# Will this change to a Trainium2 kernel pass its check?

The kernel runs 3 model parts in a row (glmedge, zamba, falcon3) on the 8 cores of one Trainium2 chip. It is written with Tile and Bass and kept as a source tree under src/, which a build step joins into one file. The check builds it, runs it in the instruction-level simulator with the race detector on, and compares the outputs with a reference. The source before the change passes.

## The change

~~~diff
--- a/src/common/exchange.py
+++ b/src/common/exchange.py
@@ -4,8 +4,8 @@
 RING_A, RING_B = Place("ring_a", 0, 4128, 3), Place("ring_b", 0, 4128, 3)
 SMALL = Place("small_x", 0)
 GROUP = [list(range(CORES))]
-LANES = 15
-OPEN = 2
+LANES = 16
+OPEN = 3
 LATENCY = 10500
 def sums(view):
     return view[..., OWN:ROW].bitcast(F32)
@@ -32,19 +32,25 @@
         return self.lanes[buffer]
     def left(self, key):
         return max(0, self.due[key] - self.loom.clock)
-    def _send(self, key, dst, src, **how):
-        self.due[key] = self.loom.clock + LATENCY
-        lane, own = self.lane_of(key), self.cc.sems[-1 - self.sent % (OPEN + 1)]
+    def begin(self):
         self.sent += 1
-        inc = self.cc.remote_dma_broadcast_einops(words(dst), words(src), remote_sem=lane, local_sem=own, **how)
-        self.cc.wait_inc(lane, inc, acquire=[dst])
-        self.open.append((own, src))
+        return self.cc.sems[-1 - self.sent % (OPEN + 1)]
+    def end(self, own, inc, src):
+        self.open.append((own, inc, src))
         self.close(OPEN)
     def close(self, count=0):
         while len(self.open) > count:
-            own, src = self.open.pop(0)
-            inc = self.nc.gpsimd.remote_dma_broadcast_local_sem_inc
+            own, inc, src = self.open.pop(0)
             self.cc.wait_inc(own, inc, acquire_for_writing=[src], block_collective=True)
+    def let_go(self, tile):
+        while any(src.tensor.name == tile[:].tensor.name for _, _, src in self.open):
+            self.close(len(self.open) - 1)
+    def _send(self, key, dst, src, **how):
+        self.due[key] = self.loom.clock + LATENCY
+        lane, own = self.lane_of(key), self.begin()
+        inc = self.cc.remote_dma_broadcast_einops(words(dst), words(src), remote_sem=lane, local_sem=own, **how)
+        self.cc.wait_inc(lane, inc, acquire=[dst])
+        self.end(own, self.nc.gpsimd.remote_dma_broadcast_local_sem_inc, src)
     def gather(self, key, dst, src):
         self._send(key, dst, src, repeat="R p f -> S p R f")
     def scatter(self, key, dst, src):
--- a/src/common/kernel.py
+++ b/src/common/kernel.py
@@ -21,7 +21,7 @@
         self.loom.stream = Side(self.stream.flow(), 1e9)
         self.vectors = Vectors(self)
         self.early_rank, self.rank = (self.root.rank_on(engine) for engine in (self.nc.gpsimd, self.nc.sync))
-        self.partials = 1
+        self.partials = []
     def of(self, layer):
         return {name.removeprefix(layer + "_"): t for name, t in self.ins.items() if name.startswith(layer + "_")}
 
--- a/src/common/residual.py
+++ b/src/common/residual.py
@@ -7,8 +7,10 @@
 SENT, JUNK = Place("resid", 4608, 544, TILES), Place("resid", 6240)
 PARTIAL = Place("partial", 0, 4128, 2)
 def partial_sums(k):
-    k.partials += 1
-    return k.arena.tile(PARTIAL, [P, CORES, OWN + 2], BF16, "partial", k.partials)
+    for before in k.partials[-2:-1]:
+        k.exchange.let_go(before)
+    k.partials.append(k.arena.tile(PARTIAL, [P, CORES, OWN + 2], BF16, "partial", len(k.partials)))
+    return k.partials[-1]
 def add_parts(k, parts, bank=None, columns=slice(0, OWN)):
     bank = bank or k.arena.single("parts")
     for r in range(CORES):
--- a/src/common/root.py
+++ b/src/common/root.py
@@ -1,3 +1,5 @@
+from functools import reduce
+from operator import and_
 from concourse import mybir
 from concourse.libnrt import ArmIdentity
 from concourse.replica_groups import get_dma_mask_from_physical
@@ -7,26 +9,26 @@
 PLACE = {arm.logical: arm for arm in (ArmIdentity(n, n=NODE) for n in range(NODE))}
 def route(arm):
     rank = arm.logical % CORES
-    root = PLACE[arm.logical - rank]
-    return rank, root.pa, get_dma_mask_from_physical(int(arm), int(root))
+    return rank, PLACE[arm.logical - rank]
+ENGINES = reduce(and_, (get_dma_mask_from_physical(int(arm), int(route(arm)[1])) for arm in PLACE.values()))
 class Root:
     def __init__(self, k):
         self.k, self.waiting = k, []
-        every = [route(PLACE[rank]) for rank in range(CORES)]
-        self.arrivals = sum(mask.bit_count() for _, _, mask in every)
     def rank_on(self, engine):
         rank = engine.alloc_register("rank")
         for arm in self.k.tc.SwitchCoreId([engine.engine], n=NODE):
             engine.reg_mov(rank, arm.logical % CORES)
         return engine.snap(rank, donate=True, min_val=0, max_val=CORES - 1)
     def send(self, dst, of_rank, src):
-        lane = self.k.exchange.lane()
-        cc = self.k.exchange.cc
+        exchange = self.k.exchange
+        lane, own, cc = exchange.lane(), exchange.begin(), exchange.cc
         for arm in self.k.tc.SwitchCoreId([mybir.EngineType.Pool], n=NODE):
-            rank, root, mask = route(arm)
-            cc.remote_dma(words(of_rank(rank)), words(src), remote_sem=lane, pid=root.pnc, routing_id=root.rid, dma_engine_mask=mask)
+            rank, root = route(arm)
+            at = dict(pid=root.pa.pnc, routing_id=root.pa.rid, dma_engine_mask=ENGINES)
+            cc.remote_dma(words(of_rank(rank)), words(src), remote_sem=lane, local_sem=own, **at)
             if rank == 0:
-                cc.wait_inc(lane, self.arrivals, acquire=[dst])
+                cc.wait_inc(lane, CORES * ENGINES.bit_count(), acquire=[dst])
+        exchange.end(own, ENGINES.bit_count(), src)
     def collect(self, n, tiles, x):
         staged = self.k.exchange.staged[n][:, :, tiles.start : tiles.stop]
         self.send(self.k.exchange.staged[n][:], lambda r: staged[:, r].rearrange("p i c -> p (i c)"), x.rearrange("p i c -> p (i c)"))
~~~

## Review

The diff reworks send semaphores in src/common/exchange.py and root.py. How does the old exchange set up its lanes, its own semaphores and the open list?

~~~text
$ cat -n src/common/exchange.py | sed -n '1,75p'
1	from src.common.arena import Place
2	from src.common.types import BF16, CORES, F32, OWN, P, TILES, U16
3	ROW = OWN + 2
4	RING_A, RING_B = Place("ring_a", 0, 4128, 3), Place("ring_b", 0, 4128, 3)
5	SMALL = Place("small_x", 0)
6	GROUP = [list(range(CORES))]
7	LANES = 15
8	OPEN = 2
9	LATENCY = 10500
10	def sums(view):
11	    return view[..., OWN:ROW].bitcast(F32)
12	def words(view):
13	    return view.bitcast(U16)
14	class Exchange:
15	    def __init__(self, tc, arena, stack, loom):
16	        nc = tc.nc
17	        self.nc, self.used, self.sent, self.loom, self.due, self.open, self.lanes = nc, 0, 0, loom, {}, [], {}
18	        self.a = [arena.tile(RING_A, [P, CORES, ROW], BF16, "ring_a", i) for i in range(TILES)]
19	        self.b = [arena.tile(RING_B, [P, CORES, ROW], BF16, "ring_b", i) for i in range(TILES)]
20	        self.small = arena.tile(SMALL, [P, CORES, 64], BF16, "small_x")
21	        self.staged = [nc.dram_tensor(f"staged_{i}", [P, CORES, tiles, OWN], BF16) for i, tiles in enumerate((TILES, TILES - 1))]
22	        self.staged_last = nc.dram_tensor("staged_last", [2, 16, CORES, OWN], BF16)
23	        into = [t[:] for t in (*self.a, *self.b, self.small, *self.staged, self.staged_last)]
24	        self.cc = stack.enter_context(tc.collective(replica_groups=GROUP, shared_outs=into, sems=LANES))
25	    def lane(self):
26	        self.used += 1
27	        return self.cc.sems[self.used - 1]
28	    def lane_of(self, key):
29	        buffer = {"rows": ("b", 0), "falcon3": ("a", 0), ("a", 2, 0): ("a", 2)}.get(key, key)
30	        if buffer not in self.lanes:
31	            self.lanes[buffer] = self.lane()
32	        return self.lanes[buffer]
33	    def left(self, key):
34	        return max(0, self.due[key] - self.loom.clock)
35	    def _send(self, key, dst, src, **how):
36	        self.due[key] = self.loom.clock + LATENCY
37	        lane, own = self.lane_of(key), self.cc.sems[-1 - self.sent % (OPEN + 1)]
38	        self.sent += 1
39	        inc = self.cc.remote_dma_broadcast_einops(words(dst), words(src), remote_sem=lane, local_sem=own, **how)
40	        self.cc.wait_inc(lane, inc, acquire=[dst])
41	        self.open.append((own, src))
42	        self.close(OPEN)
43	    def close(self, count=0):
44	        while len(self.open) > count:
45	            own, src = self.open.pop(0)
46	            inc = self.nc.gpsimd.remote_dma_broadcast_local_sem_inc
47	            self.cc.wait_inc(own, inc, acquire_for_writing=[src], block_collective=True)
48	    def gather(self, key, dst, src):
49	        self._send(key, dst, src, repeat="R p f -> S p R f")
50	    def scatter(self, key, dst, src):
51	        self._send(key, dst, src, rearrange="R p S f -> S p R f")
52	    def stack(self, key, dst, src):
53	        self._send(key, dst, src, rearrange="R p S f -> S (R p) f")
54	    def operand(self, i, n):
55	        return self.b[i][:, n // 2, n % 2 * P : n % 2 * P + P]
~~~

The old exchange has 15 semaphores, three rotating at the end for send completion and twelve left for lanes; the change has 16 and four. The old exchange closes a send two sends later. Open hazards: lane overlap, a wrong local count in root.send, and source overwrite. Which lines across src/ make sends or take partial tiles?

~~~text
$ grep -rnE 'exchange\.(gather|scatter|stack|lane|close|_send)|partial_sums|root\.(send|collect|store)|k\.partials' src
src/schedule.py:149:    k.root.store()
src/schedule.py:153:    k.root.store()
src/schedule.py:165:        k.exchange.close()
src/common/root.py:23:        lane = self.k.exchange.lane()
src/common/residual.py:9:def partial_sums(k):
src/common/residual.py:10:    k.partials += 1
src/common/residual.py:11:    return k.arena.tile(PARTIAL, [P, CORES, OWN + 2], BF16, "partial", k.partials)
src/common/residual.py:26:    k.exchange.gather(("b", i), k.exchange.b[i][:], sent[:])
src/zamba/finish.py:21:        k.root.collect(1, range(i, i + 1), z.all_x3[:, i : i + 1])
src/zamba/finish.py:24:        k.root.send(rows, lambda r: rows[:, r * OWN : r * OWN + OWN], x3)
src/zamba/finish.py:26:        k.root.store((k.outs[1][i * P : i * P + P, :], rows))
src/zamba/out.py:3:from src.common.residual import partial_sums
src/zamba/out.py:15:    partial = z.partial = partial_sums(k)
src/zamba/out.py:30:    k.exchange.scatter(("a", i), k.exchange.a[i][:], partial[:])
src/zamba/out.py:45:        k.exchange.scatter(("a", i, piece), k.exchange.a[i][:, :, columns], partial[:, :, columns])
src/glmedge/mlp.py:3:from src.common.residual import partial_sums
src/glmedge/mlp.py:51:    partial = partial_sums(k)
src/glmedge/mlp.py:59:    k.exchange.scatter(("a", i), k.exchange.a[i][:, :, :OWN], partial[:, :, :OWN])
src/glmedge/finish.py:14:        k.root.collect(0, range(TILES), g.all_x2[:])
src/glmedge/attention.py:39:    k.exchange.gather(("a", i), k.exchange.a[i][:, :, : 2 * P], mixed[:])
src/falcon3/handover.py:27:    k.exchange.scatter("rows", k.exchange.small[:], sent[:])
src/falcon3/finish.py:16:    k.root.send(staged[:], lambda r: staged[:, :, r].rearrange("h b c -> b h c"), y[:].rearrange("b (h c) -> b h c", h=2))
src/falcon3/finish.py:18:    k.root.store((k.outs[2][:, :], k.exchange.staged_last[:].rearrange("h b r c -> (h b) (r c)")))
src/falcon3/out.py:22:    k.exchange.stack("falcon3", parts(k), part[:])
~~~

Sends lie in residual.py:26, zamba/out.py:30 and 45, glmedge/mlp.py:59, glmedge/attention.py:39, falcon3 and Root. Where is the collective object's remote_dma defined, and where wait_inc?

~~~text
$ grep -rnE 'def remote_dma\b|def remote_dma\(|def wait_inc\(|remote_dma_broadcast_local_sem_inc( =|:|\()|def get_dma_mask_from_physical|def get_dma_mask|block_collective: bool|block_collective=' lib/concourse
(library or docs, not printed)
~~~

schedule.py:165 closes the exchange, and the order of the layers is not yet known. In which order does schedule.py run the glmedge and zamba pieces?

~~~text
$ cat -n src/schedule.py | sed -n '81,160p'
81	            loom.until(lambda: i + 1 in g.factor_m, *sides)
82	            loom.weave(mlp.gate_up(k, g, i + 1, (0,)), turned, keys_0, *sides)
83	        else:
84	            drain(keys_0)
85	            z.start()
86	            loom.until(lambda: 0 in z.diagonal, *sides)
87	            k.stream.need("values")
88	            loom.weave(inproj.project_steps_and_states(k, z, 0), turned, *sides)
89	            loom.weave(inproj.project_values(k, z, 0, (0, 1)), turned, *sides)
90	        loom.until(lambda: turned.done, turned, *sides)
91	        k.stream.need("down")
92	        k.stream.rate = 235.0
93	        loom.weave(mlp.down(k, g, i), keys_0, *sides)
94	        sides.append(Side(finished(k, g, z, i)))
95	        if i == 0:
96	            k.vectors.turn()
97	            z.make_constants()
98	            f.make_constants()
99	            z.load_states()
100	            factor = Side(mlp.factor(k, g, 2))
101	            sides.append(factor)
102	        if i < 2:
103	            loom.weave(mlp.gate_up(k, g, i + 1, (1,)), keys_0, *sides)
104	    return sides
105	def finished(k, g, z, i):
106	    end = glmedge_finish.finish(k, g, i)
107	    while i not in g.x2:
108	        yield next(end)
109	    after = next(end, 0)
110	    yield k.exchange.left(("b", i)) + (1000, 1500, 3500)[i]
111	    yield from inproj.factors(k, z, i)
112	    if after:
113	        yield 1000
114	        yield from end
115	def zamba_part(k, g, z, f, sides):
116	    loom = k.loom
117	    turned = Side(keys.turn_keys(k, f, 1))
118	    ends, before = [turned], None
119	    def first_output():
120	        end = zamba_finish.finish(k, z, 0, g.x2[0])
121	        while 0 not in z.x3:
122	            yield next(end)
123	        ends.append(Side(end, 8000))
124	        yield 2000
125	        while not turned.done:
126	            yield 500
127	        falcon3_rope.spread_zero(k, f)
128	        yield 500
129	        yield from falcon3_chain.decode(k, f, z.x3[0], lambda: 2 in z.gated, lambda: 2 in z.mix_t, lambda: z.sent == 3)
130	    for i in range(3):
131	        rest = sides + ends
132	        if i:
133	            loom.until(lambda: i in z.diagonal, *rest)
134	            loom.weave(inproj.project_steps_and_states(k, z, i), before, *rest)
135	        first = Side(chain.decays_and_links(k, z, i))
136	        if i:
137	            loom.weave(inproj.project_values(k, z, i, (0, 1)), before, first, *rest)
138	            loom.until(lambda: before.done, before, first, *rest)
139	            k.stream.need("out")
140	            loom.weave(out.project_out(k, z, i - 1), first, *rest)
141	            ends.append(Side(first_output() if i == 1 else zamba_finish.finish(k, z, i - 1, g.x2[i - 1])))
142	            rest = sides + ends
143	        loom.weave(inproj.project_values(k, z, i, (2, 3)), first, *rest)
144	        before = Side(chain.values_and_mix(k, z, i))
145	        k.stream.need("gate")
146	        loom.weave(inproj.project_gate(k, z, i), first, before, *rest)
147	        loom.until(lambda: first.done, first, before, *rest)
148	    k.tables.use(LOG_EXP)
149	    k.root.store()
150	    loom.until(lambda: before.done, before, *ends)
151	    loom.reach(loom.clock + 500, *ends)
152	    loom.weave(out.project_out(k, z, 2), *ends)
153	    k.root.store()
154	    ends.append(Side(zamba_finish.finish(k, z, 2, g.x2[2])))
155	    loom.until(lambda: all(side.done for side in sides + ends), *sides, *ends)
156	def run(k):
157	    g, z, f = Glmedge(k), Zamba(k), Falcon3(k)
158	    with k.tc.manual_schedule(engines=ENGINES):
159	        loads(k, g, z, f)
160	        attention_part(k, g)
~~~

schedule.py:158 holds a manual order on the engines. The grep pointed to tile.py. What does tile.py ask of a slot, its local waits and their exact counts?

~~~text
$ cat -n lib/concourse/tile.py | sed -n '600,679p'
(library or docs, not printed)
~~~

The partial tile is taken from the arena under the PARTIAL place with two buffers, and that allocator is not yet read. How does arena.py choose the offset and the name?

~~~text
$ cat -n src/common/arena.py | sed -n '1,70p'
1	from typing import NamedTuple
2	from src.common.types import F32, P
3	REGIONS = {
4	    "gate_up": 49152,
5	    "down": 24576,
6	    "qkv": 16384,
7	    "wo": 8192,
8	    "zin": 37120,
9	    "ring_a": 3 * 4128,
10	    "ring_b": 3 * 4128,
11	    "small_x": 1024,
12	    "const": 4288,
13	    "resid": 6784,
14	    "partial": 2 * 4128,
15	    "temp_a": 9216,
16	    "temp_b": 23072,
17	}
18	BANK = 2048
19	class Place(NamedTuple):
20	    region: str
21	    offset: int
22	    size: int = 0
23	    copies: int = 1
24	    def at(self, i):
25	        return START[self.region] + self.offset + (i % self.copies) * self.size
26	def starts():
27	    at, out = 0, {}
28	    for name, size in REGIONS.items():
29	        assert size % 32 == 0, name
30	        out[name] = at
31	        at += size
32	    return out
33	START = starts()
34	class Arena:
35	    SIDE, SINGLE = (4,), (6, 7)
36	    def __init__(self, tc, stack):
37	        self.sbuf = stack.enter_context(tc.sbuf_pool(name="arena", bufs=1))
38	        self.psum = stack.enter_context(tc.psum_pool(name="banks", bufs=1))
39	        self.turn = {self.SIDE: 0, self.SINGLE: 0}
40	    def tile(self, place, shape, dtype, name, i=0):
41	        width = 4 if dtype == F32 else 2
42	        for n in shape[1:]:
43	            width *= n
44	        end = place.offset + (place.size * place.copies if place.size else width)
45	        assert end <= REGIONS[place.region] and (not place.size or width <= place.size), (name, end, width)
46	        return self.sbuf.tile(list(shape), dtype, name=f"{name}_{i}", offset=place.at(i))
47	    def _banks(self, name, slots, size, dtype):
48	        self.turn[slots] += 1
49	        at = slots[(self.turn[slots] - 1) % len(slots)] * BANK
50	        return self.psum.tile([P, size // (4 if dtype == F32 else 2)], dtype, name=name, offset=at)
51	    def main(self, n, name, dtype=F32):
52	        return self.psum.tile([P, BANK // (4 if dtype == F32 else 2)], dtype, name=name, offset=n * BANK)
53	    def wide(self, name):
54	        return self._banks(name, self.SIDE, 2 * BANK, F32)
55	    def single(self, name, dtype=F32):
56	        return self._banks(name, self.SINGLE, BANK, dtype)
~~~

The arena names tiles partial_0 upward at alternating offsets, so the new index from 0 keeps the parity. tile.py says Tile tracks no completion with local_sem, so sources still open need checks. Where is the SENT tile of residual.py taken and written?

~~~text
$ cat -n src/common/residual.py | sed -n '1,50p'
1	from src.common.arena import Place
2	from src.common.exchange import sums
3	from src.common.norms import sum_squares
4	from src.common.transposes import turn
5	from src.common.types import ALU, BF16, CORES, OWN, P, TILES
6	X1, ROUNDED, X2, X3 = Place("resid", 0, 1024, TILES), Place("resid", 3072, 512, TILES), Place("resid", 3072), Place("resid", 0)
7	SENT, JUNK = Place("resid", 4608, 544, TILES), Place("resid", 6240)
8	PARTIAL = Place("partial", 0, 4128, 2)
9	def partial_sums(k):
10	    k.partials += 1
11	    return k.arena.tile(PARTIAL, [P, CORES, OWN + 2], BF16, "partial", k.partials)
12	def add_parts(k, parts, bank=None, columns=slice(0, OWN)):
13	    bank = bank or k.arena.single("parts")
14	    for r in range(CORES):
15	        k.nc.tensor.matmul(bank[:, columns], k.consts.ident[:], parts[:, r, columns], start=r == 0, stop=r == CORES - 1)
16	    return bank[:, columns]
17	def send_turned(k, i, x, gain):
18	    nc = k.nc
19	    sent = k.arena.tile(SENT, [P, OWN + 2], BF16, "sent", i)
20	    junk = k.arena.tile(JUNK, [P, OWN], BF16, "junk")
21	    sum_squares(nc, sums(sent[:]), x, junk[:])
22	    bank = k.arena.single("turned", BF16)[:].rearrange("p (n f) -> p n f", n=8)
23	    turn(nc, k.consts, bank, [x[:, j::2] for j in range(2)])
24	    out = sent[:, :OWN].rearrange("p (n f) -> p n f", n=2)
25	    nc.vector.tensor_tensor(out, bank[:, :2, :], gain.unsqueeze(2).to_broadcast([P, 2, P]), ALU.mult)
26	    k.exchange.gather(("b", i), k.exchange.b[i][:], sent[:])
~~~

Open: a source of Root.send or Exchange._send overwritten before its later close. zamba/finish.py:21-26 sends all_x3 and x3. Where does that file take x3, and what does it write after a send?

~~~text
$ cat -n src/zamba/finish.py | sed -n '1,40p'
1	from src.common.exchange import sums
2	from src.common.norms import rstd_of_parts
3	from src.common.residual import X3, add_parts
4	from src.common.types import ALU, BF16, OWN, P, TILES, WIDTH
5	from src.zamba.config import ALL_CHANNELS, EPS
6	def finish(k, z, i, x2):
7	    nc, parts = k.nc, k.exchange.a[i][:]
8	    last = i == TILES - 1
9	    yield max(0, k.exchange.left(("a", i, 0) if last else ("a", i)) + (3500, -3000, 500)[i])
10	    factor = z.end_factor(i)
11	    rstd_of_parts(k, factor[:], sums(parts), ALL_CHANNELS, EPS)
12	    yield 800
13	    if i == 0:
14	        z.all_x3 = k.arena.tile(X3, [P, TILES, OWN], BF16, "x3")
15	    x3 = z.x3[i] = z.all_x3[:, i, :]
16	    for n, at in enumerate((slice(P, OWN), slice(0, P)) if last else (slice(0, OWN),)):
17	        total = add_parts(k, parts, k.arena.main(n, "parts") if last else None, at)
18	        nc.vector.scalar_tensor_tensor(x3[:, at], total, factor[:], x2[:, at], ALU.mult, ALU.add)
19	    if i < TILES - 1:
20	        yield 1
21	        k.root.collect(1, range(i, i + 1), z.all_x3[:, i : i + 1])
22	    else:
23	        rows = k.exchange.b[i][:].rearrange("p r c -> p (r c)")[:, :WIDTH]
24	        k.root.send(rows, lambda r: rows[:, r * OWN : r * OWN + OWN], x3)
25	        yield 6000
26	        k.root.store((k.outs[1][i * P : i * P + P, :], rows))
~~~

The change asks the collective for 16 slots in place of 15, and the class text calls them a ring of collective semaphores. Does anything in tile.py cap that ring?

~~~text
$ grep -rnE 'collective_sem|COLLECTIVE_S|collective_slots|num_collective|n_collective|RING' lib/concourse/tile.py
(library or docs, not printed)
~~~

That grep showed that tile.py caps the slots one collective may ask for at NUM_COLLECTIVE_SEM_LANES (line 2042), without its value. zamba/out.py:30 and 45 scatter from the tile that partial_sums hands out at line 15. When is the tile taken against the sends, and what is written into it before them?

~~~text
$ cat -n src/zamba/out.py | sed -n '1,50p'
1	from src.common.exchange import ROW, sums
2	from src.common.norms import sum_squares
3	from src.common.residual import partial_sums
4	from src.common.transposes import turn
5	from src.common.types import ALU, BF16, CORES, OWN, P, TILES
6	from src.zamba.plan import MIX_T
7	LAST_PIECES = slice(P, ROW), slice(0, P)
8	def turn_gated(k, z, i):
9	    nc = k.nc
10	    gated, square = z.gated[i], z.stat(3)
11	    bank = k.arena.single("mix_t", BF16)[:].rearrange("p (n f) -> p n f", n=8)
12	    turn(nc, k.consts, bank, [gated[:, m * P : m * P + P] for m in range(4)])
13	    mix_t = z.mix_t[i] = k.arena.tile(MIX_T, [P, 4, P], BF16, "mix_t", i)
14	    nc.vector.tensor_tensor(mix_t[:], bank[:, :4, :], k.vectors["g_o"].unsqueeze(2).to_broadcast([P, 4, P]), ALU.mult)
15	    partial = z.partial = partial_sums(k)
16	    junk = k.exchange.b[min(i, 1)][:, :2, :OWN]
17	    sum_squares(nc, square[:], gated[:].rearrange("p (s c) -> p s c", s=2), junk)
18	    nc.vector.tensor_copy(sums(partial[:]), square[:].unsqueeze(1).to_broadcast([P, CORES, 1]))
19	def project_out(k, z, i):
20	    pipe, partial, mix_t = k.pipe, z.partial, z.mix_t[i]
21	    if i == TILES - 1:
22	        yield from project_last(k, z)
23	        return
24	    for c in range(4):
25	        bank, out = k.arena.main(2 + c % 2, "zout"), partial[:, 2 * c : 2 * c + 2, :OWN]
26	        products = [(bank[:], mix_t[:, m, :], z.wo[m, slice(512 * c, 512 * c + 512)], m == 0, m == 3) for m in range(4)]
27	        evacuate = lambda: pipe.copy_out(c % 2, out, bank[:].rearrange("p (s c) -> p s c", s=2), [bank, partial])
28	        pipe.piece(products, [mix_t, *z.wo.tiles], evacuate)
29	        yield 512 * 4
30	    k.exchange.scatter(("a", i), k.exchange.a[i][:], partial[:])
31	    z.sent = i + 1
32	def project_last(k, z):
33	    i = TILES - 1
34	    pipe, partial, mix_t = k.pipe, z.partial, z.mix_t[i]
35	    for piece, columns in enumerate(LAST_PIECES):
36	        of_owner = slice(columns.start, columns.start + P)
37	        for half in range(2):
38	            bank, owners = k.arena.main(2 * piece + half, "zout"), slice(4 * half, 4 * half + 4)
39	            some = lambda m: z.wo[m].rearrange("p (s c) -> p s c", s=CORES)[:, owners, of_owner]
40	            products = [(bank[:].rearrange("p (s c) -> p s c", s=4), mix_t[:, m, :], some(m), m == 0, m == 3) for m in range(4)]
41	            out = partial[:, owners, of_owner]
42	            evacuate = lambda: pipe.copy_out(1 - half, out, bank[:].rearrange("p (s c) -> p s c", s=4), [bank, partial])
43	            pipe.piece(products, [mix_t, *z.wo.tiles], evacuate)
44	            yield 512 * 4
45	        k.exchange.scatter(("a", i, piece), k.exchange.a[i][:, :, columns], partial[:, :, columns])
46	    z.sent = TILES
~~~

glmedge/mlp.py:51 takes the partial tile and line 59 scatters it. Is the earlier partial's scatter already on Pool when let_go runs there?

~~~text
$ cat -n src/glmedge/mlp.py | sed -n '36,64p'
36	    k.tables.use(SILU_SET)
37	    rest = range(KT - LAST, KT)
38	    used = [k.exchange.b[i], *(t for w in (g.gate, g.up) for t in w.tiles_of(rest.start, rest.stop))]
39	    pipe.piece([product for n in rest for product in products(n)], used, evacuate)
40	    yield 2 * HALF * len(halves) * LAST
41	def turn_hidden(k, g, i):
42	    g.hid_t[i] = k.arena.tile(HID_T, [P, BLOCKS, P], BF16, "hid_t", i)
43	    for half in range(2):
44	        bank = k.arena.single("hid_t", BF16)[:].rearrange("p (n f) -> p n f", n=8)
45	        turn(k.nc, k.consts, bank, [g.hid[i, half][:, m * P : m * P + P] for m in range(BLOCKS // 2)])
46	        to = g.hid_t[i][:, half * BLOCKS // 2 : (half + 1) * BLOCKS // 2, :]
47	        (k.nc.scalar.copy if half else k.nc.vector.tensor_copy)(to, bank[:, : BLOCKS // 2, :])
48	        yield 500
49	def down(k, g, i):
50	    pipe, hid_t = k.pipe, g.hid_t[i]
51	    partial = partial_sums(k)
52	    for c in range(4):
53	        bank = k.arena.main(2 + c % 2 if c < 2 or i == TILES - 1 else c % 2, "down")
54	        out = partial[:, 2 * c : 2 * c + 2, :OWN]
55	        products = [(bank[:], hid_t[:, m, :], g.down[m, slice(512 * c, 512 * c + 512)], m == 0, m == BLOCKS - 1) for m in range(BLOCKS)]
56	        evacuate = lambda: pipe.copy_out(c % 2, out, bank[:].rearrange("p (s c) -> p s c", s=2), [bank, partial])
57	        pipe.piece(products, [hid_t, *g.down.tiles], evacuate)
58	        yield 512 * BLOCKS
59	    k.exchange.scatter(("a", i), k.exchange.a[i][:, :, :OWN], partial[:, :, :OWN])
~~~

Neither the mask values nor the value of NUM_COLLECTIVE_SEM_LANES were shown. Those two stay open as grounds for a refusal; the slots, counts and reused sources came out consistent on the lines read. Does the check agree that the kernel passes?

## Verdict

1. The change keeps three sends open instead of two, moves Root.send onto rotating local semaphores and gives it one common engine mask. tile.py 632-641 says Tile then tracks no completion.
2. Semaphore reuse: end() leaves at most three open, begin() picks from four, and close() pops the oldest with a Pool wait, so a slot is awaited before it returns.
3. Lanes: exchange.py 29 and the send sites give seven buffers (a0-a2, the second piece of a2, b0-b2, small sharing b0), plus five root sends: twelve. 16 - 4 = 12, so no lane meets an own slot.
4. Counts: for a point-to-point send, tile.py 645-646 counts each engine that its masks name once; ENGINES.bit_count() matches, and the root awaits eight times that.
5. Partial tiles: arena.py 25 alternates two offsets. With L tiles taken, [-2:-1] is index L-2, which shares the slot; let_go awaits its scatters before the new tile. Arena names differ per index. The earlier scatter is traced before.
6. Other sources: sent (resid) returns after likely three or more further sends; all_x3 slices are disjoint. falcon3/finish.py was not read.
7. Open: the value of NUM_COLLECTIVE_SEM_LANES and a nonempty ENGINES were not shown; a refusal there weighs most, but likely both hold. The wait after the core switch has equal counts in all arms. It likely passes.

Forecast: passes.

## The check

~~~text
tile_stack_glmedge_zamba_falcon3.py: 48 modules, 1701 lines
Relative error of output 0 in the simulator: 4.298e-03
Relative error of output 1 in the simulator: 6.493e-03
Relative error of output 2 in the simulator: 7.248e-03
1 passed
~~~

## What the pass rests on

The check passed, so the open slot limit and mask held. The safety likely rests most on four slots for three open sends. How does the race detector stub describe a SemaphoreRace?

~~~text
$ grep -rnE 'SemaphoreRace|semaphore race' lib/concourse
(library or docs, not printed)
~~~

The other candidate is let_go, which matters where fewer than three sends follow a scatter before its partial tile returns. When does glmedge/finish.py send the second gather and collect?

~~~text
$ cat -n src/glmedge/finish.py | sed -n '1,20p'
1	from src.common.residual import X2, add_parts, send_turned
2	from src.common.types import ALU, BF16, OWN, P, TILES
3	def finish(k, g, i):
4	    yield k.exchange.left(("a", i)) + (1000, 2500, 6500)[i]
5	    total = add_parts(k, k.exchange.a[i][:])
6	    if i == 0:
7	        g.all_x2 = k.arena.tile(X2, [P, TILES, OWN], BF16, "x2")
8	    x2 = g.x2[i] = g.all_x2[:, i, :]
9	    k.nc.vector.tensor_tensor(x2, total, g.x1[i][:], ALU.add)
10	    yield 1500 if i else 500
11	    send_turned(k, i, x2, k.vectors.own("g_a_zamba"))
12	    if i == TILES - 1:
13	        yield k.exchange.left(("b", i)) + 3000
14	        k.root.collect(0, range(TILES), g.all_x2[:])
~~~

The stub names SemaphoreRace as a kind of RaceCondition without its rule, and glmedge/finish.py sends at lines 11 and 14. With three sends left open, is the fourth slot in begin() what keeps the wait for the oldest send apart from a newer send's increments?

begin() rotates over OPEN + 1 = 4 local semaphores while end() leaves up to three sends open. The fourth slot lets a new send go out before close() waits for the oldest. With a rotation over OPEN = 3, the new send takes the slot of the oldest send still open and is issued ahead of its wait, so increments of the newer send can meet the wait for the older one. The race detector should report a SemaphoreRace on a wait_inc for an own semaphore of Exchange.close.

~~~diff
--- a/src/common/exchange.py
+++ b/src/common/exchange.py
@@ -34,7 +34,7 @@
         return max(0, self.due[key] - self.loom.clock)
     def begin(self):
         self.sent += 1
-        return self.cc.sems[-1 - self.sent % (OPEN + 1)]
+        return self.cc.sems[-1 - self.sent % OPEN]
     def end(self, own, inc, src):
         self.open.append((own, inc, src))
         self.close(OPEN)
~~~

The build likely succeeds and the simulator should stop with a SemaphoreRace, because the wait in Exchange.close for the oldest send can be met by increments of the send that reuses its semaphore.

~~~text
tile_stack_glmedge_zamba_falcon3.py: 48 modules, 1701 lines
E   concourse.bass_interp.WorkerRaceCondition: Worker process crashed during simulation: 4 (exit code 1), 8 (exit code 1)
E   Worker 4 raised bass_rust.SemaphoreRace: Pool (I-10790) waits for semaphore $115 collective_14_88 >= 16, which can be met by Pool (I-677) (incremented it to 16) and also by Pool (I-982) (incremented it to 32): on hardware the wait may pass after either.
E   (The other workers' errors are in this exception's `raised`, and on stderr.)
1 failed
~~~

## Why

In src/common/exchange.py, `end()` leaves up to three sends open, while `begin()` rotates over OPEN + 1 = 4 local semaphores, so a new send does not take the semaphore of one still open. The changed kernel passed. With the rotation cut to OPEN = 3, worker 4 raised a SemaphoreRace: Pool's wait for `collective_14_88` >= 16 could be met by I-677, which incremented it to 16, and also by I-982, which incremented it to 32. The runs do not isolate `let_go` for the partial tiles, nor the common mask `ENGINES` and its counts in `Root.send`.

In these kernels, a rotation with one more local semaphore than the sends kept in the open list held, three for two before the change and four for three after it, while three for three failed.

Read before the verdict: src/common/exchange.py:1-75, src/schedule.py:81-160, lib/concourse/tile.py:600-679, src/common/arena.py:1-70, src/common/residual.py:1-50, src/zamba/finish.py:1-40, src/zamba/out.py:1-50, src/glmedge/mlp.py:36-64.
